# Will this change to a Trainium2 kernel pass its check?

The kernel runs 3 model parts in a row (ditl, mixerb, mamba370) on the 8 cores of one Trainium2 chip. It is written with Tile and Bass and kept as a source tree under src/, which a build step joins into one file. The check builds it, runs it in the instruction-level simulator with the race detector on, and compares the outputs with a reference. The source before the change passes.

## The change

~~~diff
--- a/src/common/exchange.py
+++ b/src/common/exchange.py
@@ -2,11 +2,11 @@
     "mod_a": "mod_all_a", "mod_b": "mod_all_b",
     "mix_b": "mix_all_b", "mix_a": "mix_all_a",
     "h2_b": "h2_all_b", "h2_a": "h2_all_a",
-    "part_b": "part_all_b", "part_a": "part_all_a",
+    "part_b_0": "part_all_b_0", "part_b_1": "part_all_b_1", "part_a_0": "part_all_a_0", "part_a_1": "part_all_a_1",
     "y0_b": "y0_all_b", "y0_rest": "y0_rest_b", "y0_a": "y0_all_a",
-    "partm0": "partm_all", "x2": "x2_all",
-    "partm1": "partm_all", "y1": "y1_all",
-    "rms": "rms_all", "partu": "partu_all", "y2": "h2_all_a",
+    "partm0_0": "partm_all_0", "partm0_1": "partm_all_1", "x2": "x2_all",
+    "partm1_0": "partm_all_0", "partm1_1": "partm_all_1", "y1": "y1_all",
+    "rms": "rms_all", "partu_0": "partu_all_0", "partu_1": "partu_all_1", "y2": "h2_all_a",
 }
 class Exchange:
     def __init__(self, prog):
@@ -29,6 +29,9 @@
         self._send(name, mine, rearrange=f"R p S {dims} -> S p R {dims}")
     def gather_rows(self, name, mine):
         self._send(name, mine, repeat="R p w t -> S p w R t")
+    def scatter_parts(self, name):
+        for half in ("_0", "_1"):
+            self.scatter(name + half, self.prog.sb(name + half))
     def let_pass(self, buffer):
         nc = self.prog.nc
         nc.gpsimd.keepalive_nop([nc.gpsimd.lower_ap(self.prog.sb(buffer)[:])])
--- a/src/common/memory_map.py
+++ b/src/common/memory_map.py
@@ -93,7 +93,8 @@
 _put("ub", [128, 4, 260], BF16, "boot", "min")
 for _h in "ba":
     _put("hid_" + _h, [128, 4, 256], BF16, "ffn", "sum0", at=_x - 8192 if _h == "b" else None)
-    _put("part_" + _h, [128, 8, 8, 32], BF16, "ffn", "tok1")
+    for _n in "01":
+        _put(f"part_{_h}_{_n}", [128, 8, 4, 32], BF16, "ffn", "tok1")
 _put("y0_rows_b", [128, 2, 1024], BF16, "fin", "tok1", at=BUFFERS["hT"][0])
 _put("y0_rows_a", [128, 2, 1024], BF16, "fin", "end")
 _put("ht", [128, 2, 768], BF16, "tok0", "tok1", at=BUFFERS["w_mod_a"][0])
@@ -104,7 +105,8 @@
 _put("hidm", [128, 3, 256], BF16, "chan0", "chan1")
 _put("hc", [128, 6, 256], BF16, "chan0", "chan1", at=BUFFERS["prob0"][0])
 for _i in range(2):
-    _put(f"partm{_i}", [128, 8, 6, 32], BF16, f"chan{_i}", f"sum{_i}")
+    for _n, _f in (("0", 4), ("1", 2)):
+        _put(f"partm{_i}_{_n}", [128, 8, _f, 32], BF16, f"chan{_i}", f"sum{_i}")
 _put("x2_own", [128, 6, 32], BF16, "sum0", "sum0")
 _put("y1", [128, 6, 32], BF16, "sum1", "end")
 _put("y1_rows", [128, 2, 768], BF16, "min", "end", at=BUFFERS["prob0"][0])
@@ -124,7 +126,8 @@
 _put("vdt", [128, 2, 256], BF16, "mixing", "mixing")
 for _n in ("m2", "m2g", "sqm"):
     _put(_n, [128, 2, 256], BF16, "mixing", "mout")
-_put("partu", [128, 8, 9, 32], BF16, "mout", "msum")
+for _n, _f in (("0", 4), ("1", 5)):
+    _put(f"partu_{_n}", [128, 8, _f, 32], BF16, "mout", "msum")
 _put("rst2", [128, 32], F32, "msum", "msum")
 _put("tmp2", [128, 8, 32], F32, "msum", "msum")
 _put("y2", [128, 8, 32], BF16, "msum", "end")
@@ -135,13 +138,15 @@
 for _h in "ba":
     _put("mix_all_" + _h, [128, 8, 32], BF16, "boot", "end")
     _put("h2_all_" + _h, [128, 8, 8, 32], BF16, "boot", "end")
-    _put("part_all_" + _h, [128, 8, 8, 32], BF16, "boot", "end")
+    for _n in "01":
+        _put(f"part_all_{_h}_{_n}", [128, 8, 4, 32], BF16, "boot", "end")
 _put("y0_all_a", [128, 8, 8, 32], BF16, "boot", "end")
 _put("y0_all_b", [128, 8, 6, 32], BF16, "boot", "end")
 _put("y0_rest_b", [128, 8, 2, 32], BF16, "boot", "end")
 _put("rms_all", [1, 1, 8, 32], F32, "boot", "end")
-_put("partm_all", [128, 8, 6, 32], BF16, "boot", "end")
+for _n, _f, _g in (("0", 4, 4), ("1", 2, 5)):
+    _put("partm_all_" + _n, [128, 8, _f, 32], BF16, "boot", "end")
+    _put("partu_all_" + _n, [128, 8, _g, 32], BF16, "boot", "end")
 _put("x2_all", [128, 8, 6, 32], BF16, "boot", "end")
 _put("y1_all", [128, 8, 6, 32], BF16, "boot", "end")
-_put("partu_all", [128, 8, 9, 32], BF16, "boot", "end")
 
--- a/src/common/mlp.py
+++ b/src/common/mlp.py
@@ -28,7 +28,7 @@
         last = max(m for m in range(len(made)) if banks[m] // 2 == pair)
         sec.free(made[last], prog.banks.pair(pair))
     return made
-def down_parts(prog, sec, w, hid, part, made, groups, whole=None, free=()):
+def down_parts(prog, sec, w, hid, parts, made, groups, free=()):
     nc, pe, act, dve = prog.nc, prog.pe, prog.act, prog.dve
     last = hid.shape[1] - 1
     for m in range(last + 1):
@@ -44,15 +44,24 @@
                 continue
             ready = pe.up(inst)
             src = out[:, 0 : len(tiles) * N].rearrange("p (f r t) -> p f r t", f=len(tiles), r=8)
-            dst = part[:, :, tiles[0] : tiles[-1] + 1, :].rearrange("p r f t -> p f r t")
+            part, first = parts[tiles[0] // 4], tiles[0] % 4
+            dst = part[:, :, first : first + len(tiles), :].rearrange("p r f t -> p f r t")
             lane = (dve, act)[i % 2]
             lane.after(ready)
-            lane.up(nc.vector.tensor_copy(dst, src) if lane is dve else nc.scalar.copy(dst, src))
-            sec.hold(lane, prog.banks.pair(bank // 2), whole or part)
+            m_copy = lane.up(nc.vector.tensor_copy(dst, src) if lane is dve else nc.scalar.copy(dst, src))
+            sec.free(m_copy, part)
+            sec.hold(lane, prog.banks.pair(bank // 2))
     sec.hold(pe, w, hid)
-def add_up(prog, out, parts, begun=False):
-    nc, pe = prog.nc, prog.pe
-    for s in range(8):
-        inst = nc.tensor.matmul(out, prog.sb("ident")[:], parts[:, s], start=s == 0 and not begun, stop=s == 7, skip_group_check=begun)
-    return pe.up(inst)
+def add_up(prog, sec, out, parts, begun=False):
+    nc, pe, at = prog.nc, prog.pe, 0
+    for part in parts:
+        view = part[:].rearrange("p s f t -> p s (f t)")
+        n = view.shape[2]
+        for s in range(8):
+            inst = nc.tensor.matmul(out[:, at : at + n], prog.sb("ident")[:], view[:, s], start=s == 0 and not begun, stop=s == 7, skip_group_check=begun)
+        at += n
+        m = pe.up(inst)
+        sec.free(m, part)
+    sec.free(m, prog.sb("ident"))
+    return m
 
--- a/src/common/program.py
+++ b/src/common/program.py
@@ -22,6 +22,8 @@
     def eps(self, value, n=128):
         i = EPSILONS.index(value)
         return self.arena["eps"][0:n, i : i + 1]
+    def both(self, name):
+        return [self.arena[name + half] for half in ("_0", "_1")]
     def sb(self, name):
         return self.arena[name]
 
--- a/src/ditl/ffn.py
+++ b/src/ditl/ffn.py
@@ -18,7 +18,7 @@
     nc, sb, pool = prog.nc, prog.sb, prog.pool
     hid, x1 = sb("hid_" + half), sb("x1_" + half)
     with prog.section("ffn_down_" + half) as sec:
-        down_parts(prog, sec, sb("w_dn"), hid, sb("part_" + half), None, DOWN)
+        down_parts(prog, sec, sb("w_dn"), hid, prog.both("part_" + half), None, DOWN)
         m = pool.up(nc.gpsimd.tensor_tensor(x1[:], x1[:], along(sb("gated")[:, 1, :], OWN), ALU.add))
         sec.free(m, x1, sb("gated"))
 
--- a/src/ditl/finish.py
+++ b/src/ditl/finish.py
@@ -9,13 +9,12 @@
 BANK, ROW_BANKS = 0, (6, 7)
 def finish(prog, half):
     nc, sb, dve = prog.nc, prog.sb, prog.dve
-    parts, x1, y0, mod = sb("part_all_" + half), sb("x1_" + half), sb("y0_" + half), view(prog)
+    x1, y0, mod = sb("x1_" + half), sb("y0_" + half), view(prog)
     out = prog.banks.f32(BANK)[:, 0 : FT * OWN]
     with prog.section("fin_" + half) as sec:
         if half == "b":
             idle.keep_warm(prog, sec, BANK, 6)
-        m = add_up(prog, out, parts[:].rearrange("p s f t -> p s (f t)"))
-        sec.free(m, parts, sb("ident"))
+        m = add_up(prog, sec, out, prog.both("part_all_" + half))
         dve.after(m)
         ff = out.rearrange("p (f t) -> p f t", f=FT)
         m = dve.up(nc.vector.tensor_tensor(sb("cen")[:], ff, along(mod[:, GATE2, :], OWN), ALU.mult))
--- a/src/ditl/plan.py
+++ b/src/ditl/plan.py
@@ -25,7 +25,7 @@
     sb, exchange = prog.sb, prog.exchange
     ffn.up(prog, "b")
     ffn.down(prog, "b")
-    exchange.scatter("part_b", sb("part_b"))
+    exchange.scatter_parts("part_b")
     finish.finish(prog, "b")
     exchange.gather("y0_b", sb("y0_b")[:, 0:6, :])
     ffn.up(prog, "a")
--- a/src/mamba370/out.py
+++ b/src/mamba370/out.py
@@ -11,24 +11,23 @@
 STORE_BANKS = ((0, 3), (5, 7))
 def parts(prog, sec, gated, squares):
     nc, sb, pe, act = prog.nc, prog.sb, prog.pe, prog.act
-    part, ss = sb("partu"), prog.banks.f32(SS_BANK)[:, 0:T]
-    down_parts(prog, sec, sb("w_om"), sb("m2g"), part[:, :, 0:FT, :], gated, OUT, part)
+    both, ss = prog.both("partu"), prog.banks.f32(SS_BANK)[:, 0:T]
+    down_parts(prog, sec, sb("w_om"), sb("m2g"), both, gated, OUT)
     pe.after(squares[-1])
     for i in range(2):
         inst = nc.tensor.matmul(ss, sb("ones")[:], sb("sqm")[:, i, :], start=i == 0, stop=i == 1)
     act.after(pe.up(inst))
-    act.up(nc.scalar.mul(part[:, :, FT, :], ss.rearrange("p (r t) -> p r t", r=8), 1.0 / CHANNELS))
+    m = act.up(nc.scalar.mul(both[1][:, :, 4, :], ss.rearrange("p (r t) -> p r t", r=8), 1.0 / CHANNELS))
     sec.hold(pe, sb("ones"))
-    sec.hold(act, part)
+    sec.free(m, both[1])
 def finish(prog):
     nc, sb, dve = prog.nc, prog.sb, prog.dve
-    every, y1, y2, rst, tmp = sb("partu_all"), sb("y1"), sb("y2"), sb("rst2"), sb("tmp2")
+    y1, y2, rst, tmp = sb("y1"), sb("y2"), sb("rst2"), sb("tmp2")
     n = FT * OWN
     bank = prog.banks.f32(SUM_BANK)
     with prog.section("mamba_sum") as sec:
         idle.keep_warm(prog, sec, WARM_BANK, 8)
-        m = add_up(prog, bank[:, 0 : n + OWN], every[:].rearrange("p s f t -> p s (f t)"))
-        sec.free(m, every, sb("ident"))
+        m = add_up(prog, sec, bank[:, 0 : n + OWN], prog.both("partu_all"))
         m = inverse_root(prog, rst[:], bank[:, n : n + OWN], EPS, m)
         dve.after(m)
         m = dve.up(nc.vector.tensor_tensor(tmp[:], bank[:, 0:n].rearrange("p (f t) -> p f t", f=FT), across(rst[:], FT), ALU.mult))
--- a/src/mamba370/plan.py
+++ b/src/mamba370/plan.py
@@ -53,7 +53,7 @@
             sec.hold(lane, *work)
         for lane in (act, dve):
             sec.hold(lane, *prog.banks.pairs)
-    prog.exchange.scatter("partu", sb("partu"))
+    prog.exchange.scatter_parts("partu")
 def finish(prog):
     out.finish(prog)
     prog.exchange.gather("y2", prog.sb("y2"))
--- a/src/mixerb/channel_mix.py
+++ b/src/mixerb/channel_mix.py
@@ -7,7 +7,7 @@
     bias = sb("col_b")[:, B_UP[block] : B_UP[block] + 3]
     prog.pe.after(copied[0])
     made = up_gelu(prog, sec, sb(f"cu{block}"), [hc[:, ft, :] for ft in range(FT)], hid, bias, UP_BANKS, ready)
-    down_parts(prog, sec, sb(f"cd{block}"), hid, sb(f"partm{block}"), made, DOWN, free=(copied[0], copied[1], None, made[0]))
+    down_parts(prog, sec, sb(f"cd{block}"), hid, prog.both(f"partm{block}"), made, DOWN, free=(copied[0], copied[1], None, made[0]))
     idle.table(prog, "exp")
     sec.hold(prog.pe, hc)
     sec.hold(prog.act, sb("col_b"), hid)
--- a/src/mixerb/plan.py
+++ b/src/mixerb/plan.py
@@ -6,7 +6,7 @@
         mixed = token_mix.mix(prog, sec, block, every, ready, scaled)
         normed, copied = channel_norm.normalize(prog, sec, block, mixed)
         channel_mix.run(prog, sec, block, normed, copied)
-    prog.exchange.scatter(f"partm{block}", prog.sb(f"partm{block}"))
+    prog.exchange.scatter_parts(f"partm{block}")
 def add(prog, block, name, out):
     sums.add(prog, block, out)
     prog.exchange.gather(name, out)
--- a/src/mixerb/sums.py
+++ b/src/mixerb/sums.py
@@ -7,7 +7,7 @@
 ALU = mybir.AluOpType
 def add(prog, block, out):
     nc, sb, pe, dve = prog.nc, prog.sb, prog.pe, prog.dve
-    x1, parts, bias = sb("x1m"), sb("partm_all"), sb("col_b")[:, B_DN[block] : B_DN[block] + FT]
+    x1, bias = sb("x1m"), sb("col_b")[:, B_DN[block] : B_DN[block] + FT]
     bank = prog.banks.f32(SUM_BANK)[:, 0 : FT * OWN]
     with prog.section(f"sum{block}") as sec:
         for ft in range(FT):
@@ -16,8 +16,8 @@
                                  start=ft == j == 0, stop=False, skip_group_check=True)
         if block:
             idle.keep_warm(prog, sec, WARM_BANK, 12)
-        m = add_up(prog, bank, parts[:].rearrange("p s f t -> p s (f t)"), begun=True)
-        sec.free(m, x1, parts, sb("pick"), sb("ident"))
+        m = add_up(prog, sec, bank, prog.both("partm_all"), begun=True)
+        sec.free(m, x1, sb("pick"))
         dve.after(m)
         m = dve.up(nc.vector.tensor_tensor(out[:], bank.rearrange("p (f t) -> p f t", f=FT), along(bias, OWN), ALU.add))
         sec.free(m, out, prog.banks.pair(SUM_BANK // 2), sb("col_b"))
--- a/src/schedule.py
+++ b/src/schedule.py
@@ -35,7 +35,7 @@
         ffn.down(prog, "a")
         mixer.add(prog, 0, "x2", sb("x2_own"))
         exchange.let_pass("x2_all")
-        exchange.scatter("part_a", sb("part_a"))
+        exchange.scatter_parts("part_a")
         finish.store(prog, "b")
         mamba_setup.diagonals(prog)
         mixer.mix(prog, 1, sb("x2_all"))
~~~

## Review

The diff splits each exchange of partial sums into two scatters through scatter_parts in src/common/exchange.py. This read of that file asks how _send, scatter and let_pass order a transfer against its source, its destination and other transfers.

~~~text
$ cat -n src/common/exchange.py | sed -n '1,60p'
1	BUFFER = {
2	    "mod_a": "mod_all_a", "mod_b": "mod_all_b",
3	    "mix_b": "mix_all_b", "mix_a": "mix_all_a",
4	    "h2_b": "h2_all_b", "h2_a": "h2_all_a",
5	    "part_b": "part_all_b", "part_a": "part_all_a",
6	    "y0_b": "y0_all_b", "y0_rest": "y0_rest_b", "y0_a": "y0_all_a",
7	    "partm0": "partm_all", "x2": "x2_all",
8	    "partm1": "partm_all", "y1": "y1_all",
9	    "rms": "rms_all", "partu": "partu_all", "y2": "h2_all_a",
10	}
11	class Exchange:
12	    def __init__(self, prog):
13	        self.prog = prog
14	        self.slot = {name: i for i, name in enumerate(BUFFER)}
15	    def open(self):
16	        outs = [self.prog.sb(name)[:] for name in dict.fromkeys(BUFFER.values())]
17	        return self.prog.tc.collective(replica_groups=[list(range(8))], sems=len(BUFFER), shared_outs=outs)
18	    def attach(self, handle):
19	        self.handle = handle
20	    def _send(self, name, mine, **pattern):
21	        sem, every = self.handle.sems[self.slot[name]], self.prog.sb(BUFFER[name])
22	        inc = self.handle.remote_dma_broadcast_einops(every[:], mine[:], remote_sem=sem, **pattern)
23	        self.handle.wait_inc(sem, inc, acquire=[every[:]])
24	    def gather(self, name, mine):
25	        dims = " ".join("abcd"[: len(mine.shape) - 1])
26	        self._send(name, mine, repeat=f"R p {dims} -> S p R {dims}")
27	    def scatter(self, name, mine):
28	        dims = " ".join("abcd"[: len(mine.shape) - 2])
29	        self._send(name, mine, rearrange=f"R p S {dims} -> S p R {dims}")
30	    def gather_rows(self, name, mine):
31	        self._send(name, mine, repeat="R p w t -> S p w R t")
32	    def let_pass(self, buffer):
33	        nc = self.prog.nc
34	        nc.gpsimd.keepalive_nop([nc.gpsimd.lower_ap(self.prog.sb(buffer)[:])])
~~~

The read of src/common/exchange.py showed that open takes one semaphore per BUFFER name and that _send sends, then calls wait_inc with acquire of the destination alone. Five more names mean five more semaphores. This grep for collective, wait_inc and remote_dma_broadcast_einops asks where the library defines them and whether it sets any semaphore limit.

~~~text
$ grep -rnE 'def collective|def wait_inc|remote_dma_broadcast_einops|shared_outs|def keepalive_nop|num_semaphores|MAX_SEM|NUM_SEM|def alloc_semaphore' lib/concourse
(library or docs, not printed)
~~~

The diff replaces sec.hold of the whole part by sec.free and adds scatter_parts. This grep over src/common asks where the section methods free and hold, the arena placement, the lanes and each user of the partial tiles are written.

~~~text
$ grep -rnE 'def |part|class |semaphore' src/common
src/common/idle.py:2:def table(prog, name):
src/common/idle.py:4:def keep_warm(prog, sec, bank, n):
src/common/arena.py:4:def _bytes(shape, dtype):
src/common/arena.py:9:def check_plan():
src/common/arena.py:14:            apart = a1 <= b0 or b1 <= a0 or dies_a < born_b or dies_b < born_a
src/common/arena.py:15:            assert apart, f"{a} [{a0}:{a1}] and {b} [{b0}:{b1}] live on the same bytes"
src/common/arena.py:16:class Arena:
src/common/arena.py:17:    def __init__(self, nc):
src/common/arena.py:26:    def __getitem__(self, name):
src/common/banks.py:4:class Banks:
src/common/banks.py:5:    def __init__(self, nc):
src/common/banks.py:7:    def pair(self, i):
src/common/banks.py:9:    def f32(self, bank):
src/common/banks.py:11:    def b16(self, bank):
src/common/banks.py:13:    def wide(self, i, cols):
src/common/stream.py:2:class Queue:
src/common/stream.py:3:    def __init__(self, tc, name, engine):
src/common/stream.py:5:        self.sems = [tc.alloc_semaphore(f"stream_{name}{i}") for i in range(RING[name])]
src/common/stream.py:6:        self.paced = tc.alloc_semaphore(f"paced_{name}")
src/common/stream.py:8:class Stream:
src/common/stream.py:9:    def __init__(self, prog):
src/common/stream.py:13:    def run(self, name, loads, queue="sp", after=None):
src/common/lanes.py:3:class Lane:
src/common/lanes.py:4:    def __init__(self, tc, name, engine):
src/common/lanes.py:6:        self.sem = tc.alloc_semaphore("lane_" + name)
src/common/lanes.py:7:    def up(self, inst):
src/common/lanes.py:11:    def after(self, *marks):
src/common/lanes.py:15:class Section:
src/common/lanes.py:16:    def __init__(self, prog, name):
src/common/lanes.py:18:    def __enter__(self):
src/common/lanes.py:24:    def free(self, mark, *tensors):
src/common/lanes.py:26:    def hold(self, lane, *tensors):
src/common/lanes.py:28:    def loaded(self, sem, count, *tensors):
src/common/lanes.py:30:    def __exit__(self, kind, value, trace):
src/common/lanes.py:38:def make_lanes(tc):
src/common/mlp.py:4:def up_gelu(prog, sec, w, tiles, hid, bias, banks, ready=None):
src/common/mlp.py:9:    def step(m, k):
src/common/mlp.py:31:def down_parts(prog, sec, w, hid, part, made, groups, whole=None, free=()):
src/common/mlp.py:47:            dst = part[:, :, tiles[0] : tiles[-1] + 1, :].rearrange("p r f t -> p f r t")
src/common/mlp.py:51:            sec.hold(lane, prog.banks.pair(bank // 2), whole or part)
(98 lines in all)
~~~

The src/common listing placed Section, free and hold at lines 15, 24 and 26 of src/common/lanes.py, but did not show their bodies. The library listing did not settle a semaphore limit. Because the diff replaces hold by free in down_parts, this read asks what each records and what the section's exit declares for a tile.

~~~text
$ cat -n src/common/lanes.py | sed -n '1,50p'
1	from concourse import mybir
2	ENGINES = ("pe", "act", "dve", "pool")
3	class Lane:
4	    def __init__(self, tc, name, engine):
5	        self.name, self.eng, self.n = name, engine, 0
6	        self.sem = tc.alloc_semaphore("lane_" + name)
7	    def up(self, inst):
8	        inst.then_inc(self.sem, 1)
9	        self.n += 1
10	        return (self, self.n)
11	    def after(self, *marks):
12	        for m in marks:
13	            if m is not None:
14	                self.eng.wait_ge(m[0].sem, m[1])
15	class Section:
16	    def __init__(self, prog, name):
17	        self.prog, self.name, self.done, self.held = prog, name, {}, []
18	    def __enter__(self):
19	        for lane in self.prog.lanes:
20	            lane.n = 0
21	        self.guard = self.prog.tc.tile_critical(name=self.name, done=self.done)
22	        self.guard.__enter__()
23	        return self
24	    def free(self, mark, *tensors):
25	        self.done.setdefault((mark[0].sem, mark[1]), []).extend(t[:] for t in tensors)
26	    def hold(self, lane, *tensors):
27	        self.held.append((lane, tensors))
28	    def loaded(self, sem, count, *tensors):
29	        self.done.setdefault((sem, count), []).extend(t[:] for t in tensors)
30	    def __exit__(self, kind, value, trace):
31	        if kind is None:
32	            for lane, tensors in [h for h in self.held if h[0].n]:
33	                self.free((lane, lane.n), *tensors)
34	            for lane in self.prog.lanes:
35	                if lane.n:
36	                    self.done.setdefault((lane.sem, lane.n), [])
37	        return self.guard.__exit__(kind, value, trace)
38	def make_lanes(tc):
39	    nc = tc.nc
40	    return [Lane(tc, n, e) for n, e in zip(ENGINES, (nc.tensor, nc.scalar, nc.vector, nc.gpsimd))]
~~~

In src/common/lanes.py, free records a tile under one semaphore and count, and hold resolves to the lane's last count at exit; both go into done for tile_critical. A part tile can now be listed under several counts of one semaphore. This grep asks where tile_critical and its done map are handled.

~~~text
$ grep -rnE 'tile_critical|done: |def collective\(|sems: int|wait_inc\(' lib/concourse/tile.py
(library or docs, not printed)
~~~

The grep showed no definition of tile_critical in lib/concourse/tile.py; it pointed there to wait_inc at line 727, to a sems parameter at line 2030, to collective_slots_wanted at line 2110 and to collective at line 2266. This grep of the docs asks what a done map may hold for one tile under several counts, and what limits collective semaphores.

~~~text
$ grep -rnE 'done=|`done`|done map|sems=|collective_slots|semaphores (per|in all|left)|at most [0-9]+ sem' docs
(library or docs, not printed)
~~~

The docs hits at line 147 of docs/trainium-docs/programming-models/02-tile.md show that a tile listed in done at more than one key counts as finished once every one of them is reached, so repeated free is sound. Open are the group edges at tile 4, stale names, memory layout, PSUM start flags, semaphore supply and buffer reuse. This grep over src asks for the groups, names and offsets.

~~~text
$ grep -rnE '\bDOWN\b|\bOUT\b|part_|partm|partu|BUFFERS\[|add_up\(|_BANKS? *[,=]|^def _put|skip_group_check' src
src/ditl/norm1.py:7:WARM_BANK, COLUMN_BANK = 4, 7
src/ditl/norm1.py:25:        idle.keep_warm(prog, sec, WARM_BANK, 6)
src/ditl/norm1.py:33:                idle.keep_warm(prog, sec, WARM_BANK, 3)
src/ditl/proj.py:8:BANKS, WARM_BANK = (0, 1), 5
src/ditl/proj.py:35:            idle.keep_warm(prog, sec, WARM_BANK, 5)
src/ditl/proj.py:37:        idle.keep_warm(prog, sec, WARM_BANK, 2 if half == "b" else 4)
src/ditl/mix.py:3:O_BANKS, T_BANK = (4, 5), 6
src/ditl/norm2.py:3:SUM_BANK, SQUARE_BANK = 2, 3
src/ditl/norm2.py:6:    m = center(prog, sec, prog.sb("x1_" + half)[:], prog.sb("x1h_" + half)[:], SUM_BANK, ready, rounded)
src/ditl/norm2.py:7:    sec.free(scale(prog, sec, h2[:], EPS, SQUARE_BANK, m), h2)
src/ditl/plan.py:28:    exchange.scatter("part_b", sb("part_b"))
src/ditl/mod.py:4:BANK, COND_BANK = 6, 4
src/ditl/mod.py:30:def add_up(prog, sec, part):
src/ditl/mod.py:43:        add_up(prog, sec, "b")
src/ditl/finish.py:9:BANK, ROW_BANKS = 0, (6, 7)
src/ditl/finish.py:12:    parts, x1, y0, mod = sb("part_all_" + half), sb("x1_" + half), sb("y0_" + half), view(prog)
src/ditl/finish.py:17:        m = add_up(prog, out, parts[:].rearrange("p s f t -> p s (f t)"))
src/ditl/finish.py:30:        turn_rows(prog, sec, parts, rows, ROW_BANKS, (prog.act, prog.dve))
src/ditl/attention.py:4:S_BANKS, PT_BANKS = (0, 1, 2), (3, 7)
src/ditl/ffn.py:7:UP_BANKS, DOWN = (0, 1, 2, 3), ((4, (0, 1)), (5, (2, 3)), (6, (4, 5)), (7, (6, 7)))
src/ditl/ffn.py:21:        down_parts(prog, sec, sb("w_dn"), hid, sb("part_" + half), None, DOWN)
src/ditl/qkv.py:6:Q_BANK, K_BANK, V_BANK = 4, 7, 6
src/ditl/qkv.py:7:WARM_BANK = 5
src/ditl/qkv.py:14:        ready = add_up(prog, sec, "a")
src/ditl/qkv.py:30:        idle.keep_warm(prog, sec, WARM_BANK, 6)
src/mixerb/sums.py:6:from src.mixerb.config import B_DN, FT, OWN, ROW_BANKS, SUM_BANK, WARM_BANK
src/mixerb/sums.py:10:    x1, parts, bias = sb("x1m"), sb("partm_all"), sb("col_b")[:, B_DN[block] : B_DN[block] + FT]
src/mixerb/sums.py:16:                                 start=ft == j == 0, stop=False, skip_group_check=True)
src/mixerb/sums.py:18:            idle.keep_warm(prog, sec, WARM_BANK, 12)
src/mixerb/sums.py:19:        m = add_up(prog, bank, parts[:].rearrange("p s f t -> p s (f t)"), begun=True)
src/mixerb/sums.py:27:        turn_rows(prog, sec, [prog.sb("y1_all")], rows, ROW_BANKS, (prog.act, prog.dve))
src/mixerb/config.py:9:ROW_BANKS, X1_PAIRS, TURN_BANKS = (6, 7), (3, 0), (2, 3)
src/mixerb/config.py:11:WARM_BANK = 4
src/mixerb/config.py:12:UP_BANKS, SUM_BANK = (4, 5, 6), 2
src/mixerb/config.py:13:DOWN = ((7, (0, 1)), (0, (2, 3)), (1, (4,)), (4, (5,)))
src/mixerb/plan.py:9:    prog.exchange.scatter(f"partm{block}", prog.sb(f"partm{block}"))
src/mixerb/channel_norm.py:4:from src.mixerb.config import B_C, B_TD, EPS, G_C, HALF, MEAN, RSTD, TURN_BANKS, VAR, WARM_BANK, X1_PAIRS
src/mixerb/channel_norm.py:20:    idle.keep_warm(prog, sec, WARM_BANK, 14)
src/mixerb/channel_mix.py:3:from src.mixerb.config import B_UP, DOWN, FT, UP_BANKS
src/mixerb/channel_mix.py:9:    made = up_gelu(prog, sec, sb(f"cu{block}"), [hc[:, ft, :] for ft in range(FT)], hid, bias, UP_BANKS, ready)
(95 lines in all)
~~~

The grep showed separate groups below and from tile 4 in DOWN of src/ditl/ffn.py and src/mixerb/config.py, so no group crosses a half there; it did not reach OUT in src/mamba370, nor the memory_map or semaphore supply. This read of the map asks how _put places a tile.

~~~text
$ cat -n src/common/memory_map.py | sed -n '1,80p'
1	from concourse import mybir
2	ORDER = (
3	    "boot", "mod", "norm1", "qkv", "attn", "proj", "ffn", "fin",
4	    "tok0", "chan0", "sum0", "tok1", "chan1", "sum1",
5	    "min", "mixing", "mout", "msum", "end",
6	)
7	PHASE = {name: i for i, name in enumerate(ORDER)}
8	F32, BF16 = mybir.dt.float32, mybir.dt.bfloat16
9	SLAB = 212_000
10	BUFFERS = {}
11	_at = {"next": 0}
12	def _put(name, shape, dtype, born, dies, at=None):
13	    size = 4 if dtype == F32 else 2
14	    for d in shape[1:]:
15	        size *= d
16	    off = _at["next"] if at is None else at
17	    BUFFERS[name] = (off, shape, dtype, PHASE[born], PHASE[dies])
18	    _at["next"] = off + size + -size % 32
19	    return _at["next"]
20	_put("ident", [128, 128], BF16, "boot", "end", at=0)
21	_put("zeros", [128, 512], BF16, "boot", "end")
22	_put("steps", [128, 384], BF16, "boot", "end")
23	_put("mask3", [128, 384], BF16, "boot", "end")
24	_put("ones", [128, 128], BF16, "boot", "end")
25	_put("pick32", [128, 2, 32], F32, "boot", "boot")
26	_put("pick", [128, 2, 32], BF16, "boot", "end")
27	_put("b_v", [1, 128], BF16, "boot", "qkv")
28	_put("one", [1, 1], F32, "boot", "end")
29	_put("one_row", [1, 128], F32, "boot", "end")
30	_put("rms_row", [1, 1, 32], F32, "sum1", "sum1")
31	_put("ones_row", [1, 512], BF16, "boot", "end")
32	_put("vec_a", [22, 128], BF16, "boot", "attn")
33	_put("vec_m", [48, 128], BF16, "boot", "mod")
34	_put("vec_b", [78, 128], BF16, "boot", "attn")
35	_put("col_a", [128, 22], F32, "boot", "end")
36	_put("col_m", [128, 48], F32, "boot", "qkv")
37	_put("col_b", [128, 78], F32, "boot", "end")
38	_put("eps", [128, 2], F32, "boot", "end")
39	_put("heads", [128, 12], BF16, "boot", "end")
40	_put("skip", [128, 4], F32, "boot", "end")
41	_put("cond_in", [1, 128], BF16, "boot", "mod")
42	_put("cond", [128, 1], BF16, "mod", "mod")
43	_put("mod_mine_a", [128, 16], F32, "mod", "mod")
44	_put("mod_mine_b", [128, 32], F32, "mod", "mod")
45	_put("mod", [128, 48], F32, "norm1", "end")
46	_put("stat1", [128, 4, 20], F32, "norm1", "norm1")
47	_put("gated", [128, 2, 8], F32, "norm1", "end")
48	_put("shift2", [128, 8], BF16, "proj", "proj")
49	_put("b_up", [128, 4], F32, "proj", "ffn")
50	_put("cen", [128, 8, 32], F32, "proj", "end")
51	_put("sq", [128, 8, 32], BF16, "proj", "end")
52	_put("root", [128, 32], F32, "proj", "end")
53	_put("stat2", [128, 64], F32, "attn", "attn")
54	_put("w_mod_a", [128, 2048], BF16, "boot", "mod", at=11_776)
55	_put("w_mod_b", [128, 4096], BF16, "boot", "mod")
56	_put("w_q", [128, 8, 128], BF16, "boot", "qkv")
57	_put("w_k", [128, 8, 128], BF16, "boot", "qkv")
58	_put("w_v", [128, 8, 128], BF16, "boot", "qkv")
59	_put("w_o", [128, 8, 1024], BF16, "boot", "proj")
60	_put("w_up", [128, 8, 512], BF16, "boot", "ffn")
61	_put("w_dn", [128, 4, 1024], BF16, "boot", "sum0")
62	for _i in range(2):
63	    _put(f"g_t{_i}", [128, 768], BF16, "boot", "sum1")
64	    _put(f"b_t{_i}", [128, 768], BF16, "boot", "sum1")
65	    _put(f"tu{_i}", [128, 2, 384], BF16, "boot", "sum1")
66	    _put(f"td{_i}", [128, 3, 256], BF16, "boot", "sum1")
67	    _put(f"cu{_i}", [128, 6, 384], BF16, "boot", "sum1")
68	    _put(f"cd{_i}", [128, 3, 768], BF16, "boot", "sum1")
69	_put("w_in", [128, 8, 772], BF16, "boot", "min")
70	_put("w_om", [128, 2, 1024], BF16, "boot", "mout")
71	for _i in range(4):
72	    _x = _put(f"x{_i}", [128, 1024], BF16, "boot", "norm1", at=110_208 if _i == 0 else None)
73	_put("xh", [128, 4, 1024], BF16, "norm1", "norm1")
74	_put("hT", [128, 8, 512], BF16, "norm1", "qkv")
75	_put("qT", [128, 512], BF16, "qkv", "attn")
76	_put("kT", [128, 512], BF16, "qkv", "attn")
77	_put("val", [128, 4, 128], BF16, "qkv", "attn")
78	for _i in range(4):
79	    _put(f"prob{_i}", [128, 512], BF16, "attn", "attn")
80	for _i in range(4):
~~~

The map showed a cursor: without at, _put places a tile at next, and it rounds the following offset up to 32 bytes; 2048 plus 2048 bytes replaces 4096. Still open are OUT in src/mamba370 and any name that the split deletes. This grep of src asks for every BUFFERS lookup, OUT and quoted part name.

~~~text
$ grep -rnE 'BUFFERS\[|\bOUT\b|"part[mu_]|f"part|down_parts\(|[^r.]parts\[|turn_rows\(prog, sec, parts|add_up\(prog, (out|bank)|let_pass\(|^    parts =' src
src/ditl/plan.py:28:    exchange.scatter("part_b", sb("part_b"))
src/ditl/finish.py:12:    parts, x1, y0, mod = sb("part_all_" + half), sb("x1_" + half), sb("y0_" + half), view(prog)
src/ditl/finish.py:17:        m = add_up(prog, out, parts[:].rearrange("p s f t -> p s (f t)"))
src/ditl/finish.py:30:        turn_rows(prog, sec, parts, rows, ROW_BANKS, (prog.act, prog.dve))
src/ditl/ffn.py:21:        down_parts(prog, sec, sb("w_dn"), hid, sb("part_" + half), None, DOWN)
src/ditl/loads.py:21:    parts = [(mod[:, i : i + 1024], w[:, 2048 + i : 3072 + i]) for i in range(0, 4096, 1024)]
src/mixerb/sums.py:10:    x1, parts, bias = sb("x1m"), sb("partm_all"), sb("col_b")[:, B_DN[block] : B_DN[block] + FT]
src/mixerb/sums.py:19:        m = add_up(prog, bank, parts[:].rearrange("p s f t -> p s (f t)"), begun=True)
src/mixerb/plan.py:9:    prog.exchange.scatter(f"partm{block}", prog.sb(f"partm{block}"))
src/mixerb/channel_mix.py:10:    down_parts(prog, sec, sb(f"cd{block}"), hid, sb(f"partm{block}"), made, DOWN, free=(copied[0], copied[1], None, made[0]))
src/mixerb/token_mix.py:39:    parts = [(j, n, banks.wide(X1_PAIRS[j], HALF)[:, n, :]) for j in range(2) for n in range(2)]
src/schedule.py:31:        exchange.let_pass("y0_all_b")
src/schedule.py:37:        exchange.let_pass("x2_all")
src/schedule.py:38:        exchange.scatter("part_a", sb("part_a"))
src/schedule.py:45:        exchange.let_pass("y1_all")
src/common/mlp.py:31:def down_parts(prog, sec, w, hid, part, made, groups, whole=None, free=()):
src/common/mlp.py:53:def add_up(prog, out, parts, begun=False):
src/common/mlp.py:56:        inst = nc.tensor.matmul(out, prog.sb("ident")[:], parts[:, s], start=s == 0 and not begun, stop=s == 7, skip_group_check=begun)
src/common/memory_map.py:17:    BUFFERS[name] = (off, shape, dtype, PHASE[born], PHASE[dies])
src/common/memory_map.py:96:    _put("part_" + _h, [128, 8, 8, 32], BF16, "ffn", "tok1")
src/common/memory_map.py:97:_put("y0_rows_b", [128, 2, 1024], BF16, "fin", "tok1", at=BUFFERS["hT"][0])
src/common/memory_map.py:99:_put("ht", [128, 2, 768], BF16, "tok0", "tok1", at=BUFFERS["w_mod_a"][0])
src/common/memory_map.py:105:_put("hc", [128, 6, 256], BF16, "chan0", "chan1", at=BUFFERS["prob0"][0])
src/common/memory_map.py:107:    _put(f"partm{_i}", [128, 8, 6, 32], BF16, f"chan{_i}", f"sum{_i}")
src/common/memory_map.py:110:_put("y1_rows", [128, 2, 768], BF16, "min", "end", at=BUFFERS["prob0"][0])
src/common/memory_map.py:111:_put("stat3", [128, 2, 20], F32, "tok0", "chan1", at=BUFFERS["stat1"][0])
src/common/memory_map.py:112:_put("uc", [128, 4, 256], BF16, "min", "mixing", at=BUFFERS["w_o"][0])
src/common/memory_map.py:127:_put("partu", [128, 8, 9, 32], BF16, "mout", "msum")
src/common/memory_map.py:132:    _put("y2_rows" + _n, [128, 512], BF16, "end", "end", at=BUFFERS["w_o"][0] if _n == "00" else None)
src/common/memory_map.py:138:    _put("part_all_" + _h, [128, 8, 8, 32], BF16, "boot", "end")
src/common/memory_map.py:143:_put("partm_all", [128, 8, 6, 32], BF16, "boot", "end")
src/common/memory_map.py:146:_put("partu_all", [128, 8, 9, 32], BF16, "boot", "end")
src/common/exchange.py:5:    "part_b": "part_all_b", "part_a": "part_all_a",
src/common/exchange.py:7:    "partm0": "partm_all", "x2": "x2_all",
src/common/exchange.py:8:    "partm1": "partm_all", "y1": "y1_all",
src/common/exchange.py:9:    "rms": "rms_all", "partu": "partu_all", "y2": "h2_all_a",
src/common/exchange.py:32:    def let_pass(self, buffer):
src/common/store.py:7:def turn_rows(prog, sec, parts, rows, banks, lanes):
src/mamba370/config.py:17:OUT, SS_BANK, SUM_BANK = ((2, (0, 1)), (3, (2, 3)), (5, (4, 5)), (7, (6, 7))), 6, 2
src/mamba370/decay.py:27:    dve.after(dve.up(nc.vector.tensor_copy(parts[:, 0], a[:])))
(51 lines in all)
~~~

OUT in src/mamba370/config.py pairs tiles without crossing tile 4, and no BUFFERS lookup at old names exists; the origin of parts at src/ditl/finish.py line 30 was not shown. The earlier library grep pointed to lines 2110 and 2030 of lib/concourse/tile.py: can collective grant the larger semaphore count?

~~~text
$ cat -n lib/concourse/tile.py | sed -n '2086,2160p'
(library or docs, not printed)
~~~

Lines 2110 to 2113 of lib/concourse/tile.py reckon what a collective would take from the pool with the larger of collective_sem_count and sems as the ring; how many pool semaphores remain was not shown. The diff's add_up starts a second group in one PSUM bank. What do the docs say start does to the bank's other columns?

~~~text
$ grep -rnE 'start=True|start_flag|has_written|pending.?zero|zero region|skip_group_check' docs
(library or docs, not printed)
~~~

Lines 13 and 14 of docs/trainium-docs/memories/02-psum.md say that start clears has_written bits and leaves the data, across the bank in the quadrants that the matmul writes. Remaining from the grep: where does parts at src/ditl/finish.py line 30 come from, now that the diff drops the local?

~~~text
$ cat -n src/ditl/finish.py | sed -n '8,34p'
8	ALU = mybir.AluOpType
9	BANK, ROW_BANKS = 0, (6, 7)
10	def finish(prog, half):
11	    nc, sb, dve = prog.nc, prog.sb, prog.dve
12	    parts, x1, y0, mod = sb("part_all_" + half), sb("x1_" + half), sb("y0_" + half), view(prog)
13	    out = prog.banks.f32(BANK)[:, 0 : FT * OWN]
14	    with prog.section("fin_" + half) as sec:
15	        if half == "b":
16	            idle.keep_warm(prog, sec, BANK, 6)
17	        m = add_up(prog, out, parts[:].rearrange("p s f t -> p s (f t)"))
18	        sec.free(m, parts, sb("ident"))
19	        dve.after(m)
20	        ff = out.rearrange("p (f t) -> p f t", f=FT)
21	        m = dve.up(nc.vector.tensor_tensor(sb("cen")[:], ff, along(mod[:, GATE2, :], OWN), ALU.mult))
22	        sec.free(m, prog.banks.pair(BANK // 2))
23	        dve.after(m)
24	        m = dve.up(nc.vector.tensor_tensor(y0[:], sb("cen")[:], x1[:], ALU.add))
25	        sec.free(m, y0, x1, sb("mod"), sb("cen"))
26	def store(prog, half):
27	    rows = prog.sb("y0_rows_" + half)
28	    with prog.section("y0_rows_" + half) as sec:
29	        parts = [prog.sb(n) for n in (("y0_all_b", "y0_rest_b") if half == "b" else ("y0_all_a",))]
30	        turn_rows(prog, sec, parts, rows, ROW_BANKS, (prog.act, prog.dve))
31	    rows_out(prog, prog.outs[0], 256 if half == "b" else 0, rows)
~~~

Lines 26 to 31 of src/ditl/finish.py answer the question: store builds its own parts list at line 29, so the dropped local leaves no stale name there. Still open are the number of free pool semaphores and how the scheduler places the paired sends.

## Verdict

1. The change splits each partial-sum tile in two, frees a half at its own copies' counts and sends each half on its own semaphore.
2. Completion: previously hold used the lane's last count (src/common/lanes.py:26-33). Now free records each copy, on both lanes. The Tile page, line 147, finishes a tile only when all its keys are reached, so no half leaves early. The squares in partu_1 carry their own mark.
3. Groups: DOWN in src/ditl/ffn.py:7 and src/mixerb/config.py:13, and OUT in src/mamba370/config.py:17, do not cross tile 4.
4. Memory: the cursor at src/common/memory_map.py:16-18 advances by the same totals: 2048+2048 for 4096, 2048+1024 for 3072, 2048+2560 for 4608 bytes. Of the tiles that keep their names, only x2_all and y1_all move, up by 4608 bytes, since the halves of partu_all now stand ahead of them; no BUFFERS lookup uses an old name.
5. PSUM: the new add_up starts its second group after the first stopped, in other columns. The PSUM page, line 13, says start clears bits, not data. In sums, begun keeps start false.
6. Reuse of partm_all halves weighs most: block 1's mix takes x2_all, whose pieces leave after add_up's last mark, behind both halves' reads. Each half of each block has its own semaphore.
7. Queue: src/common/exchange.py:20-23 sends, then declares the arrivals with wait_inc; every core runs the same order, so a cycle is unlikely.
8. Open: the pool's remaining semaphores were not counted; 23 slots against 18 likely fit. The kernel likely passes.

Forecast: passes.

## The check

~~~text
tile_stack_ditl_mixerb_mamba370.py: 50 modules, 1763 lines
Relative error of output 0 in the simulator: 2.345e-03
Relative error of output 1 in the simulator: 5.201e-03
Relative error of output 2 in the simulator: 6.734e-03
1 passed
~~~

## What the pass rests on

The check passed with relative errors of at most 6.734e-03, which settles the verdict but not its reason. The changed down_parts frees a half at each copy's mark. This read of the changed src/common/mlp.py asks whether anything orders the dve copy against the act copy into the same half.

~~~text
$ cat -n src/common/mlp.py | sed -n '28,68p'
28	        last = max(m for m in range(len(made)) if banks[m] // 2 == pair)
29	        sec.free(made[last], prog.banks.pair(pair))
30	    return made
31	def down_parts(prog, sec, w, hid, parts, made, groups, free=()):
32	    nc, pe, act, dve = prog.nc, prog.pe, prog.act, prog.dve
33	    last = hid.shape[1] - 1
34	    for m in range(last + 1):
35	        pe.after(made[m] if made else None)
36	        for i, (bank, tiles) in enumerate(groups):
37	            if m == 0 and i < len(free):
38	                pe.after(free[i])
39	            out = prog.banks.f32(bank)
40	            for k, ft in enumerate(tiles):
41	                inst = nc.tensor.matmul(out[:, k * N : (k + 1) * N], w[:, m, ft * 128 : (ft + 1) * 128], hid[:, m, :],
42	                                        start=m == 0 and k == 0, stop=m == last, skip_group_check=True)
43	            if m < last:
44	                continue
45	            ready = pe.up(inst)
46	            src = out[:, 0 : len(tiles) * N].rearrange("p (f r t) -> p f r t", f=len(tiles), r=8)
47	            part, first = parts[tiles[0] // 4], tiles[0] % 4
48	            dst = part[:, :, first : first + len(tiles), :].rearrange("p r f t -> p f r t")
49	            lane = (dve, act)[i % 2]
50	            lane.after(ready)
51	            m_copy = lane.up(nc.vector.tensor_copy(dst, src) if lane is dve else nc.scalar.copy(dst, src))
52	            sec.free(m_copy, part)
53	            sec.hold(lane, prog.banks.pair(bank // 2))
54	    sec.hold(pe, w, hid)
55	def add_up(prog, sec, out, parts, begun=False):
56	    nc, pe, at = prog.nc, prog.pe, 0
57	    for part in parts:
58	        view = part[:].rearrange("p s f t -> p s (f t)")
59	        n = view.shape[2]
60	        for s in range(8):
61	            inst = nc.tensor.matmul(out[:, at : at + n], prog.sb("ident")[:], view[:, s], start=s == 0 and not begun, stop=s == 7, skip_group_check=begun)
62	        at += n
63	        m = pe.up(inst)
64	        sec.free(m, part)
65	    sec.free(m, prog.sb("ident"))
66	    return m
~~~

Lines 45 to 53 of src/common/mlp.py answer the question: each copy waits for its own PE mark, and those lines show no wait between the dve and act copies of one half. The marks freed at line 52 therefore carry the order towards the send. Does the check fail when the dve copy's mark is left out?

Line 52 of src/common/mlp.py lists each half under the mark of every copy into it, so the half counts as finished only when both dve and act have reached their counts. In the DOWN groups each half gets copies from both lanes, and lines 49 to 51 make each wait for PE. With the dve mark gone, the send of a half of part_b waits for the act copy only, and the dve copy into the same tile is unordered with the send's read.

~~~diff
--- a/src/common/mlp.py
+++ b/src/common/mlp.py
@@ -49,7 +49,8 @@
             lane = (dve, act)[i % 2]
             lane.after(ready)
             m_copy = lane.up(nc.vector.tensor_copy(dst, src) if lane is dve else nc.scalar.copy(dst, src))
-            sec.free(m_copy, part)
+            if lane is act:
+                sec.free(m_copy, part)
             sec.hold(lane, prog.banks.pair(bank // 2))
     sec.hold(pe, w, hid)
 def add_up(prog, sec, out, parts, begun=False):
~~~

The build likely succeeds, and the run likely stops with a data race, a RaceCondition between a dve tensor_copy into a half, likely part_b_0 or part_b_1, and the send that reads it.

~~~text
tile_stack_ditl_mixerb_mamba370.py: 50 modules, 1764 lines
E   concourse.bass_interp.WorkerRaceCondition: Worker process crashed during simulation: 1 (exit code 1), 2 (exit code 1), 3 (exit code 1), 4 (exit code 1), 5 (exit code 1), 6 (exit code 1), 7 (exit code 1), 8 (exit code 1)
E   Worker 1 raised bass_rust.RaceCondition: Single-core race (core 0)
E   READ(timed_kernel/part_b_0_184) without proper synchronization with prior op WRITE(timed_kernel/part_b_0_184) which is DVE instruction #78, but this READ is only synchronized with DVE instructions through #77.
E   Prior Instruction I-1292 : DVE TensorCopy wait:S[DMAHOSTGEN0_88]>=32 out=[dt.bfloat16@timed_kernel/part_b_0_184_set:[[1024, 128], [32, 2], [128, 8], [1, 32]]] in=[dt.float32@pair2_set:[[1024, 128], [1, 512]]]  update:S[lane_dve]++1 layer=timed_kernel
E   Current Instruction I-1311 :  PL RemoteDMABroadcastHostgenTriggerAnt wait:S[lane_act]>=44 out=[dt.bfloat16@timed_kernel/part_all_b_0_238_set:[[1024, 128], [1, 1024]]] in=[dt.bfloat16@timed_kernel/part_b_0_184_set:[[1024, 128], [1, 1024]]] contiguous_bytes=256 remote_sem=126 remote_sem_name=collective_6_88 local_sem_update=SyncUpdate(sync_type='semaphore', id=146, ant_name='DMAHOSTGEN3_88', update_mode='sem-add-imm', update_value=16, update_reg=None) src_stride_d=256 src_stride_i=262144 src_stride_j=0 dst_stride_s=256 dst_stride_i=262144 dst_stride_j=0 dim_i=128 dim_j=1 dst_shared=False cce=0 cce_dtype=0 replica_group_size=8 port_peer_only=False  layer=timed_kernel
E   Prior WRITE AP: PhysicalAccessPattern(ap=[[1024, 128], [32, 2], [128, 8], [1, 32]], offset=0, dtype=dt.bfloat16, dynamic_ap_info=None, memref='timed_kernel/part_b_0_184', memsetref='timed_kernel/part_b_0_184_set', shape_register=None, bass_ap=None)
E   Current READ AP: PhysicalAccessPattern(ap=[[1024, 128], [1, 128]], offset=0, dtype=dt.bfloat16, dynamic_ap_info=None, memref='timed_kernel/part_b_0_184', memsetref='timed_kernel/part_b_0_184_set', shape_register=None, bass_ap=None)
E   Shadow view of prior WRITE:833
E   Shadow view of current READ:835
E   Prior Instruction Traceback:
E     File "test_sim_stack_ditl_mixerb_mamba370.py", line 1161, in test_tile_stack_ditl_mixerb_mamba370
E       _rtest()
E     File "test_sim_stack_ditl_mixerb_mamba370.py", line 867, in test_tile_stack_ditl_mixerb_mamba370
E       _ret = tile_stack_ditl_mixerb_mamba370_kernel(tc, ins, outs)
E     File "src/main.py:8, in tile_stack_ditl_mixerb_mamba370_kernel
E       schedule__run(tc, ins, outs)
E     File "src/schedule.py:30, in schedule__run
E       ditl_plan__feed_forward(prog)
E     File "src/ditl/plan.py:27, in ditl_plan__feed_forward
E       ditl_ffn__down(prog, "b")
E     File "src/ditl/ffn.py:21, in ditl_ffn__down
E       common_mlp__down_parts(prog, sec, sb("w_dn"), hid, prog.both("part_" + half), None, ditl_ffn__DOWN)
E     File "src/common/mlp.py:51, in common_mlp__down_parts
E       m_copy = lane.up(nc.vector.tensor_copy(dst, src) if lane is dve else nc.scalar.copy(dst, src))
E   Current Instruction Traceback:
E     File "test_sim_stack_ditl_mixerb_mamba370.py", line 1161, in test_tile_stack_ditl_mixerb_mamba370
E       _rtest()
E     File "test_sim_stack_ditl_mixerb_mamba370.py", line 867, in test_tile_stack_ditl_mixerb_mamba370
E       _ret = tile_stack_ditl_mixerb_mamba370_kernel(tc, ins, outs)
E     File "src/main.py:8, in tile_stack_ditl_mixerb_mamba370_kernel
E       schedule__run(tc, ins, outs)
E     File "src/schedule.py:30, in schedule__run
E       ditl_plan__feed_forward(prog)
E     File "src/ditl/plan.py:28, in ditl_plan__feed_forward
E       exchange.scatter_parts("part_b")
E     File "src/common/exchange.py:34, in scatter_parts
E       self.scatter(name + half, self.prog.sb(name + half))
E     File "src/common/exchange.py:29, in scatter
E       self._send(name, mine, rearrange=f"R p S {dims} -> S p R {dims}")
E     File "src/common/exchange.py:22, in _send
...
E     File "concourse/bass.py", line 830, in remote_dma_broadcast_einops
E   caused by RuntimeError: in instruction I-1311: OpDebugInfo(OpDebugInfoData { op_name: None, tensorizer_id: None, filename: Some("tile_stack_ditl_mixerb_mamba370.py"), lineno: Some(283), bass_funcname: Some("common_exchange__Exchange._send"), kernel_name: Some("test_tile_stack_ditl_mixerb_mamba370:timed_kernel"), 
E   (The other workers' errors are in this exception's `raised`, and on stderr.)
1 failed
~~~

## Why

In src/common/mlp.py, down_parts calls sec.free for each copy into a half, so Section.free in src/common/lanes.py puts that half in done under marks of both lane_dve and lane_act. The changed kernel passed. With the dve marks alone removed, all 8 workers raised, and worker 1's printed error was a RaceCondition: the send of part_b_0 waited for lane_act>=44 and was synchronized with DVE instructions only through #77, while the DVE copy into the tile was #78. The runs isolate the dve marks; they do not isolate the act marks, the reuse of the partm_all halves between blocks, or the PSUM groups in add_up.

In these runs, sends of part tiles filled by dve and act held with done marks covering both lanes' copies, and the send of part_b_0 raced when the dve marks were missing.

Read before the verdict: src/common/exchange.py:1-60, src/common/lanes.py:1-50, src/common/memory_map.py:1-80, lib/concourse/tile.py:2086-2160, src/ditl/finish.py:8-34.
